# Will this change to a Trainium2 kernel pass its check?

The kernel runs 3 model parts in a row (olmo, olmoed, whisper) on the 8 cores of one Trainium2 chip. It is written with Tile and Bass and kept as a source tree under src/, which a build step joins into one file. The check builds it, runs it in the instruction-level simulator with the race detector on, and compares the outputs with a reference. The source before the change passes.

## The change

~~~diff
--- a/src/olmo/stages.py
+++ b/src/olmo/stages.py
@@ -53,7 +53,7 @@
         query_or_key(k, k.bank(b, [P, CW], F32, f"k{i}"), "k", i)
     project(k, k.vps[0], "w_v", 0, range(0, 4))
     sent = send_statistics(k, 6)
-    k.stream(k.gu_loads[:5], behind=sent, depth=DEPTH)
+    k.stream(k.gu_loads[:4], behind=sent, depth=DEPTH)
     project(k, k.vps[0], "w_v", 0, range(4, KT))
     k.nc.scalar.copy(k.v[0][:], k.vps[0][:])
 def attention(k):
@@ -102,7 +102,7 @@
     o_project(k, 0, (4, 5))
     keep_warm(k, 3, 6)
     o_project(k, 1, (4, 5))
-    k.stream(k.gu_loads[5:] + k.down_loads, behind=k.ex.gate("y0"), depth=DEPTH)
+    k.stream(k.gu_loads[4:] + k.down_loads, behind=k.ex.gate("y0"), depth=DEPTH)
     x_part(k, 1, (6, 7, 4, 5))
     keep_warm_in(k, 14, k.x2ps[1, 0][:])
 def hidden(k):
--- a/src/olmoed/loads.py
+++ b/src/olmoed/loads.py
@@ -38,7 +38,7 @@
         n = 4 if x < XT - 1 else 2
         for i in range(0, 4, n):
             t = k.tile(f"wd{x}_{i}", [128, n, DT], area=area, at=at + i)
-            loads.append(Load((t, src[:, i : i + n]), piece=2048))
+            loads.append(Load((t, src[:, i : i + n])))
             for j in range(n):
                 k.wd[x, i + j] = t[:, j]
     return loads
--- a/src/olmoed/stages.py
+++ b/src/olmoed/stages.py
@@ -58,5 +58,4 @@
     gate_up_half(k, 1, wait=WAIT_UP)
     hidden(k)
     exchange_hidden(k)
-    keep_warm(k, 46, "warm")
 
--- a/src/schedule.py
+++ b/src/schedule.py
@@ -1,6 +1,7 @@
 from src.common.handover import add_halves, store, store_slots, sums_to_all, sums_to_rank0
 from src.common.isa import P
 from src.common.order import follow
+from src.common.products import keep_warm
 from src.olmo import plan as olmo_plan
 from src.olmo import stages as olmo_stages
 from src.olmo.config import D
@@ -29,12 +30,12 @@
         olmo_stages.output_projection(olmo)
         olmoed_constants(olmoed)
         heads = olmoed_loads.attention_loads(olmoed)
-        olmoed.stream([olmoed_loads.small_load(olmoed), *heads[:4]])
+        olmoed.stream([olmoed_loads.small_load(olmoed), *heads[:5]])
         olmo_stages.hidden(olmo)
         sent = olmo_stages.first_sums(olmo)
-        olmoed.stream(heads[4:5], behind=sent)
+        olmoed.stream(heads[5:6], behind=sent)
         sent = olmo_stages.first_rows(olmo, olmoed.x)
-        olmoed.stream(heads[5:] + olmoed_loads.expert_loads(olmoed), behind=sent)
+        olmoed.stream(heads[6:] + olmoed_loads.expert_loads(olmoed), behind=sent)
         olmoed_plan.receive(olmoed, olmo)
         olmoed_stages.prepare(olmoed)
         olmoed_stages.attention(olmoed)
@@ -52,6 +53,7 @@
     return sums
 def run_olmoed(olmo, olmoed, whisper, sums):
     overflow(olmoed)
+    keep_warm(olmoed, 40, "warm")
     with olmoed.ex.phase(olmoed_plan.SUMS, sums):
         vector_tiles(whisper)
         whisper.stream(whisper_loads.first_loads(whisper))
--- a/src/whisper/cross_kv.py
+++ b/src/whisper/cross_kv.py
@@ -7,8 +7,8 @@
 class CrossKV:
     def __init__(self, k):
         self.k, self.fill, self.n, self.keys_done, self.tiles = k, k.fill, 0, False, 0
-        self.memT = k.tile("memT", [128, KT, KEYS], area="later")
-        self.KTp = k.tile("KTp", [128, 3, KEYS], area="later")
+        self.memT = k.tile("memT", [128, KT, KEYS], area="later", at=44)
+        self.KTp = k.tile("KTp", [128, 3, KEYS], area="later", at=59)
         k.nc.gpsimd.memset(self.KTp[0:64, 2, :], 0.0)
         unit = {"T": self.mem_tiles, "K": self.keys, "H": self.last_head_keys, "V": self.values}
         for what in PLAN["kv_order"].split():
@@ -36,7 +36,7 @@
         k, nc, frames = self.k, self.k.nc, self.frames(half)
         if i == 0:
             self.fill.flush()
-            self.kp = [k.bank((("k0", "k1"), ("k2", "t0"))[half][p], name="k_ps") for p in range(2)]
+            self.kp = [k.bank((("k0", "k1"), ("k2", "k1"))[half][p], name="k_ps") for p in range(2)]
         for p, ps in enumerate(self.kp):
             weight = k.w_ck[:, i, 128 * p:128 * p + 128]
             nc.tensor.matmul(ps[:, 0:384], weight, self.memT[:, i, frames], start=(i == 0), stop=(i == KT - 1))
--- a/src/whisper/loads.py
+++ b/src/whisper/loads.py
@@ -16,22 +16,19 @@
     return [(t, out, src[lo:hi, :, :]) for out, lo, hi in cuts]
 def first_loads(k):
     k.maps("mem_raw")
-    return [Load(*gb_parts(k, "a"), *row_parts(k, "b_k", "b_v", "b_q", "b_o"))]
+    small = Load(*gb_parts(k, "a"), *row_parts(k, "b_k", "b_v", "b_q", "b_o"), *vbias_parts(k))
+    piece = PLAN["piece"]
+    return [small, audio(k, (0, 1), piece), audio(k, (2, 3), piece), weight(k, "w_ck", piece), audio(k, (4, 5), piece)]
 def input_loads(k):
     return [
         weight(k, "w_k"),
         weight(k, "w_v"),
         weight(k, "w_q"),
-        Load(*gb_parts(k, "cm"), *row_parts(k, "b_cq", "b_co", "b_down"), *vbias_parts(k)),
-        weight(k, "w_ck"),
-        audio(k, (0,)),
-        audio(k, (1,)),
-        audio(k, (2,)),
+        Load(*gb_parts(k, "cm"), *row_parts(k, "b_cq", "b_co", "b_down")),
         Load(*out_parts(k, "w_o")),
-        audio(k, (3, 4), piece=PLAN["piece"]),
     ]
 def query_loads(k):
-    return [audio(k, (5,), piece=PLAN["piece"]), weight(k, "w_cq", piece=PLAN["piece"])]
+    return [weight(k, "w_cq", piece=PLAN["piece"])]
 def value_loads(k):
     t, src = k.tile("w_up", [128, KT, HID], area="later"), by_partition(k.ins["w_up"])
     up = [(t, t[:, i:i + 2, :], src[:, i:i + 2, :]) for i in range(0, KT, 2)]
--- a/src/whisper/plan.py
+++ b/src/whisper/plan.py
@@ -29,8 +29,8 @@
     sets=("mix", "x1", "maxima", "outputs", "mixA", "mixB", "x2", "down0", "down1", "rows"),
 )
 PLAN = {
-    "warm0": 33, "warm_a": 3, "qkvw": 4, "e3w": 14, "e4w": 17, "e5w": 2, "ln_m": 4,
-    "e1": 10, "e2": 21, "ln_c": 3, "cq": 2, "per_pair": 2,
+    "warm0": 6, "warm_a": 3, "qkvw": 4, "e3w": 14, "e4w": 17, "e5w": 2, "ln_m": 4,
+    "e0": 22, "e1": 4, "e2": 6, "ln_c": 3, "cq": 2, "per_pair": 2,
     "rescale_at": 5,
     "piece": 1280,
     "kv_order": "T00 T01 T10 T11 T20 T21 K00 T30 K01 T31 K02 K03 T40 K04 T41 K05 K06 T50 K07 T51 K08 K09 "
--- a/src/whisper/stages.py
+++ b/src/whisper/stages.py
@@ -27,13 +27,15 @@
 def start(k):
     k.fill = Fill()
     k.gb_a = gain_bias_evac(k, "a", gain_bias_rows(k, "a", "k0"))[0]
+    k.kv = CrossKV(k)
+    k.fill.emit(PLAN["e0"])
+    k.fill.flush()
     keep_warm(k, PLAN["warm0"], "S1")
 def first_norm(k):
     hT = ln_input(k)
     copy_x_own(k)
     return hT
 def self_attention_half(k, hT):
-    k.kv = CrossKV(k)
     keep_warm(k, PLAN["warm_a"], "S1")
     qkv = project_qkv(k, hT)
     keep_warm(k, PLAN["qkvw"], "S1", 256)
~~~

## Review

The diff moves the CrossKV construction into start(k) in src/whisper/stages.py, ahead of the layer norm, and emits 22 units there. This look reads that file: what stands between start, first_norm and self_attention_half, and which banks and tiles do these functions name?

~~~text
$ cat -n src/whisper/stages.py | sed -n '1,80p'
1	from src.common.order import Fill
2	from src.common.place import Side
3	from src.common.products import keep_warm
4	from src.whisper.config import HALF, T
5	from src.whisper.cross_attn import cross_attention, cross_maxima, cross_output, cross_queries
6	from src.whisper.cross_kv import CrossKV
7	from src.whisper.layernorm import ln_gathered, ln_input
8	from src.whisper.loads import down_loads, query_loads, value_loads
9	from src.whisper.masks import build_perm, copy_x_own, finish_masks
10	from src.whisper.mlp import mlp
11	from src.whisper.plan import PHASE, PLAN
12	from src.whisper.self_attn import project_qkv, self_attention, self_output
13	from src.whisper.vectors import gain_bias_evac, gain_bias_rows
14	def receive_buffers(k):
15	    shared = PHASE.tiles(k)
16	    for t, n in ((k.recs_f, 3), (k.recmA, 1), (k.recmB, 2)):
17	        k.nc.gpsimd.memset(t[:, 8 * n * HALF:], 0.0)
18	    k.recs = k.recs_f[:, 0:24 * HALF].rearrange("p (r c) -> p r c", r=8)
19	    k.recd = (k.recd0[:], k.recd1[:])
20	    k.nc.gpsimd.memset(k.recf[:, 1:], 0.0)
21	    return shared
22	def prepare(k):
23	    k.maps("gates")
24	    k.side = Side(k, "const")
25	    build_perm(k)
26	    finish_masks(k)
27	def start(k):
28	    k.fill = Fill()
29	    k.gb_a = gain_bias_evac(k, "a", gain_bias_rows(k, "a", "k0"))[0]
30	    keep_warm(k, PLAN["warm0"], "S1")
31	def first_norm(k):
32	    hT = ln_input(k)
33	    copy_x_own(k)
34	    return hT
35	def self_attention_half(k, hT):
36	    k.kv = CrossKV(k)
37	    keep_warm(k, PLAN["warm_a"], "S1")
38	    qkv = project_qkv(k, hT)
39	    keep_warm(k, PLAN["qkvw"], "S1", 256)
40	    self_attention(k, *qkv)
41	    k.stream(query_loads(k), behind=k.gates["mix"])
42	    k.fill.emit(PLAN["e1"])
43	    self_output(k)
44	    k.fill.emit(PLAN["e2"])
45	def cross_attention_half(k):
46	    hT = ln_gathered(k, k.rec1, k.gb_c, k.perm[:], "c")
47	    k.stream(value_loads(k), behind=k.gates["ln_c"])
48	    cross_queries(k, hT)
49	    diag = cross_maxima(k)
50	    k.stream(down_loads(k), behind=k.gates["maxima"])
51	    cross_attention(k, diag)
52	    cross_output(k)
53	def last_norm(k):
54	    k.hT_m = ln_gathered(k, k.rec2, k.gb_m, k.c.ident[0:T, 0:T], "m")
55	def last_product(k):
56	    mlp(k, k.hT_m)
~~~

The last look showed start at lines 27-30 holding a new Fill, the gain rows and the warm products, with bank "k0" named for the rows, and CrossKV built later at line 36. This look opens src/whisper/cross_kv.py, a file of the diff: which tiles and banks does each unit use?

~~~text
$ cat -n src/whisper/cross_kv.py | sed -n '1,80p'
1	from src.common.isa import AF, BF
2	from src.common.order import apart
3	from src.common.products import contract, copies, transposes
4	from src.whisper.config import GH, KEYS, KT
5	from src.whisper.plan import PLAN
6	from src.whisper.vectors import vbias_columns
7	class CrossKV:
8	    def __init__(self, k):
9	        self.k, self.fill, self.n, self.keys_done, self.tiles = k, k.fill, 0, False, 0
10	        self.memT = k.tile("memT", [128, KT, KEYS], area="later")
11	        self.KTp = k.tile("KTp", [128, 3, KEYS], area="later")
12	        k.nc.gpsimd.memset(self.KTp[0:64, 2, :], 0.0)
13	        unit = {"T": self.mem_tiles, "K": self.keys, "H": self.last_head_keys, "V": self.values}
14	        for what in PLAN["kv_order"].split():
15	            self.fill.add(unit[what[0]], int(what[1]), int(what[2:] or 0))
16	    def need_keys(self):
17	        while not self.keys_done:
18	            self.fill.emit(1)
19	        self.fill.flush()
20	    def need_values(self, t):
21	        while self.tiles <= t:
22	            self.fill.emit(1)
23	        if self.tiles == t + 1:
24	            self.fill.flush()
25	    def frames(self, half):
26	        return slice(384 * half, 384 * half + 384)
27	    def mem_tiles(self, t, half):
28	        k = self.k
29	        at = f"k{(2 * t + half) % 3}" if t < 3 else f"S{t % 2}{'ab'[half]}"
30	        ps = k.bank(at, [128, 5, 128], BF, "memT_ps")
31	        transposes(k, ps, [k.mem_raw[t][:, 5 * half + i::KT] for i in range(5)])
32	        self.fill.flush()
33	        [copy] = copies(k, "DA"[half])
34	        self.fill.later(copy, self.memT[:, 5 * half:5 * half + 5, 128 * t:128 * t + 128], ps[:])
35	    def keys(self, half, i):
36	        k, nc, frames = self.k, self.k.nc, self.frames(half)
37	        if i == 0:
38	            self.fill.flush()
39	            self.kp = [k.bank((("k0", "k1"), ("k2", "t0"))[half][p], name="k_ps") for p in range(2)]
40	        for p, ps in enumerate(self.kp):
41	            weight = k.w_ck[:, i, 128 * p:128 * p + 128]
42	            nc.tensor.matmul(ps[:, 0:384], weight, self.memT[:, i, frames], start=(i == 0), stop=(i == KT - 1))
43	        if i == KT - 1:
44	            if half == 0:
45	                vbias_columns(k, "t0")
46	            for p, ps in enumerate(self.kp):
47	                self.fill.later(nc.scalar.activation, self.KTp[:, p, frames], ps[:, 0:384], AF.Identity, bias=k.vb[:, p:p + 1])
48	    def last_head_keys(self, first, _):
49	        k, nc = self.k, self.k.nc
50	        if first == 0:
51	            self.k4 = k.bank("k0", name="k4_ps")
52	        for i in (first, first + 1):
53	            for half in range(2):
54	                out, frames = self.k4[64 * half:64 * half + 64, 0:384], self.memT[:, i, self.frames(half)]
55	                nc.tensor.matmul(out, k.w_ck[:, i, 256:320], frames, start=(i == 0), stop=(i == KT - 1))
56	        if first == KT - 2:
57	            self.keys_done = True
58	            for half in range(2):
59	                rows = slice(64 * half, 64 * half + 64)
60	                dst = self.KTp[64:128, 2, self.frames(half)]
61	                self.fill.later(nc.scalar.activation, dst, self.k4[rows, 0:384], AF.Identity, bias=k.vb[rows, 2:3])
62	    def values(self, t, part):
63	        k = self.k
64	        if part == 0:
65	            self.fill.flush()
66	            self.n += 1
67	            self.vp = k.bank(f"k{self.n % 2}", name="v_ps")
68	        ps, steps = self.vp, range(5 * part, 5 * part + 5)
69	        contract(k, ps[:, 0:320], lambda i: self.memT[:, i, 128 * t:128 * t + 128], lambda i: k.w_cv[:, i, :], steps, part == 0, part == 1)
70	        if part == 1:
71	            self.tiles += 1
72	            [copy] = copies(k, PLAN["v_evac"][t])
73	            self.fill.later(self.store_values, copy, t, ps)
74	    def store_values(self, copy, t, ps):
75	        evac = copy(self.k.Vaug[:, t, :, 0:64], ps[:, 0:320].rearrange("p (h d) -> p h d", h=GH))
76	        apart(self.k, evac, self.k.ones_fill[t], "values and ones are alternating columns, which Tile takes as one span")
~~~

The first look did show that start lies before first_norm and that "k0" holds the gain rows. This look, from the plan hunk of the diff, opens src/whisper/plan.py: how are the areas, banks and phases laid out, and what is the full kv_order of units?

~~~text
$ cat -n src/whisper/plan.py | sed -n '1,60p'
1	from src.common.arena import Span
2	from src.common.exchange import Phase
3	from src.common.isa import F32
4	from src.whisper.config import COLS, GH, HALF, PAD, T
5	AREAS = {
6	    "early": Span("mid", 0, 64),
7	    "later": Span("low"),
8	    "act": Span("turn", 12),
9	    "act_m": Span("turn", 0, 8),
10	    "x": Span("turn", 8, 4),
11	    "const": Span("rest", 4, 4),
12	    "act_c": Span("rest", 8, 14),
13	    "recv": Span("rest", 23.75),
14	}
15	EARLY = ("w_k", "w_v", "w_q", "w_ck", "w_cq", "w_o")
16	BANK = {"k0": 0, "k1": 1, "k2": 2, "t0": 3, "S0": 4, "S0a": 4, "S0b": 5, "S1": 6, "S1a": 6, "S1b": 7}
17	PHASE = Phase(
18	    "recv",
19	    {
20	        **{name: ([128, n * (8 * HALF + PAD)],) for name, n in (("recs_f", 3), ("recmA", 1), ("recmB", 2))},
21	        "rec1": ([T, 8, 86], F32),
22	        "mrec": ([T, GH], F32),
23	        "orec": ([128, GH, HALF],),
24	        "rec2": ([T, 8, 86], F32),
25	        "recd0": ([T, 8, COLS // 2],),
26	        "recd1": ([T, 8, COLS // 2],),
27	        "recf": ([T, 8, COLS],),
28	    },
29	    sets=("mix", "x1", "maxima", "outputs", "mixA", "mixB", "x2", "down0", "down1", "rows"),
30	)
31	PLAN = {
32	    "warm0": 33, "warm_a": 3, "qkvw": 4, "e3w": 14, "e4w": 17, "e5w": 2, "ln_m": 4,
33	    "e1": 10, "e2": 21, "ln_c": 3, "cq": 2, "per_pair": 2,
34	    "rescale_at": 5,
35	    "piece": 1280,
36	    "kv_order": "T00 T01 T10 T11 T20 T21 K00 T30 K01 T31 K02 K03 T40 K04 T41 K05 K06 T50 K07 T51 K08 K09 "
37	                "K10 K11 K12 K13 K14 K15 K16 K17 K18 K19 H0 H2 H4 H6 H8 "
38	                "V00 V01 V10 V11 V20 V21 V30 V31 V40 V41 V50 V51",
39	    "v_evac": "AAADDD",
40	}
~~~

Those lines showed that 22 units run through K09, using banks k0 to k2, S0a to S1b and, by vbias_columns, t0. Hazards named: an evacuation in Fill left behind its bank's reuse, memory of early CrossKV tiles, and load order. This look reads the Fill that line 1 of src/whisper/stages.py imports: when does it release evacuations, and what ordering does it add?

~~~text
$ cat -n src/common/order.py | sed -n '1,75p'
1	from concourse import mybir
2	class Pipeline:
3	    def __init__(self, k, name, *hops):
4	        self.sems = {h: k.tc.alloc_semaphore(f"{name}_{h}") for h in hops}
5	        self.count, self.done = dict.fromkeys(hops, 0), {}
6	        self.section = k.tc.tile_critical(name=name, done=self.done)
7	    def __enter__(self):
8	        self.section.__enter__()
9	        return self
10	    def __exit__(self, *error):
11	        for hop, n in self.count.items():
12	            self.done.setdefault((self.sems[hop], n), [])
13	        return self.section.__exit__(*error)
14	    def signal(self, hop, instruction, tiles=()):
15	        instruction.then_inc(self.sems[hop], 1)
16	        self.count[hop] += 1
17	        if tiles:
18	            self.done[self.sems[hop], self.count[hop]] = list(tiles)
19	    def wait(self, engine, hop, count=None):
20	        engine.wait_ge(self.sems[hop], self.count[hop] if count is None else count)
21	class Fill:
22	    def __init__(self):
23	        self.units, self.late = [], []
24	    def add(self, fn, *args):
25	        self.units.append((fn, args))
26	    def emit(self, n):
27	        for _ in range(min(n, len(self.units))):
28	            fn, args = self.units.pop(0)
29	            fn(*args)
30	    def drain(self):
31	        self.emit(len(self.units))
32	        self.flush()
33	    def later(self, fn, *args, **how):
34	        self.late.append((fn, args, how))
35	    def flush(self):
36	        while self.late:
37	            fn, args, how = self.late.pop(0)
38	            fn(*args, **how)
39	def follow(tc, later, earlier, why):
40	    sync = mybir.DependencyInfo(mybir.DependencyClass.Sync, mybir.DependencyReason.DATA)
41	    tc.add_manual_dep(later, earlier.ins.name, sync, reason=why)
42	def apart(k, a, b, why):
43	    k.tc.declare_no_dep(a.ins, b.ins, reason=why)
~~~

The file src/whisper/cross_kv.py showed that memT is written from early on and that line 12 zeroes one part of KTp, [0:64, 2, :]. This look, from the schedule hunk of the diff, reads src/schedule.py: where does start stand?

~~~text
$ cat -n src/schedule.py | sed -n '14,93p'
14	from src.whisper import plan as whisper_plan
15	from src.whisper import stages as whisper_stages
16	from src.whisper.config import T as TEXT
17	from src.whisper.masks import fills_on_pool, masks_on_pool
18	from src.whisper.vectors import vector_tiles
19	def run(olmo, olmoed, whisper):
20	    olmoed.tile("x", [P, D], area="x")
21	    sums = run_olmo(olmo, olmoed, whisper)
22	    run_olmoed(olmo, olmoed, whisper, sums)
23	    run_whisper(olmo, olmoed, whisper)
24	def run_olmo(olmo, olmoed, whisper):
25	    with olmo.ex.phase(olmo_plan.PHASE, [*olmo_plan.PHASE.tiles(olmo), olmoed.x]):
26	        olmo_stages.start(olmo)
27	        olmo_stages.queries_keys_values(olmo)
28	        olmo_stages.attention(olmo)
29	        olmo_stages.output_projection(olmo)
30	        olmoed_constants(olmoed)
31	        heads = olmoed_loads.attention_loads(olmoed)
32	        olmoed.stream([olmoed_loads.small_load(olmoed), *heads[:4]])
33	        olmo_stages.hidden(olmo)
34	        sent = olmo_stages.first_sums(olmo)
35	        olmoed.stream(heads[4:5], behind=sent)
36	        sent = olmo_stages.first_rows(olmo, olmoed.x)
37	        olmoed.stream(heads[5:] + olmoed_loads.expert_loads(olmoed), behind=sent)
38	        olmoed_plan.receive(olmoed, olmo)
39	        olmoed_stages.prepare(olmoed)
40	        olmoed_stages.attention(olmoed)
41	        olmoed_stages.partial_rows(olmoed)
42	        olmoed_stages.routing(olmoed)
43	        olmoed.stream(olmoed_loads.late_expert_loads(olmoed))
44	        olmoed_stages.finished_rows(olmoed)
45	        olmo_stages.last_rows(olmo)
46	        olmoed.stream(olmoed_loads.down_loads(olmoed, range(5)))
47	        masks_on_pool(whisper)
48	        sums = olmoed_plan.SUMS.tiles(olmoed)
49	        olmoed.nc.gpsimd.memset(olmoed.halves[TEXT:, 1:], 0.0)
50	        olmoed_stages.experts(olmoed)
51	        whisper_stages.prepare(whisper)
52	    return sums
53	def run_olmoed(olmo, olmoed, whisper, sums):
54	    overflow(olmoed)
55	    with olmoed.ex.phase(olmoed_plan.SUMS, sums):
56	        vector_tiles(whisper)
57	        whisper.stream(whisper_loads.first_loads(whisper))
58	        down(olmoed)
59	        sums_to_all(olmoed, olmoed.y, olmoed.halves, TEXT)
60	        fills_on_pool(whisper)
61	        sent = olmoed.ex.let_go(olmoed.y[0:1, 0:1])
62	        whisper.stream(whisper_loads.input_loads(whisper), behind=sent)
63	        whisper_stages.start(whisper)
64	        whisper.tile("x", [P, D], area="x")
65	        add_halves(olmoed, olmoed.halves, whisper.x, range(3), slice(0, TEXT))
66	        sums_to_rank0(olmoed, olmoed.y, olmoed.halves, TEXT)
67	def run_whisper(olmo, olmoed, whisper):
68	    with whisper.ex.phase(whisper_plan.PHASE, whisper_stages.receive_buffers(whisper)):
69	        hT = whisper_stages.first_norm(whisper)
70	        add_halves(olmoed, olmoed.halves, whisper.x, (3,), slice(0, TEXT))
71	        add_halves(olmoed, olmoed.halves, whisper.x, range(4), slice(TEXT, P))
72	        whisper_stages.self_attention_half(whisper, hT)
73	        whisper_stages.cross_attention_half(whisper)
74	        whisper_stages.last_norm(whisper)
75	        stores = [
76	            store(olmo, olmo.out[0:P, :], olmoed.x[:], whisper.nc.sync),
77	            store_slots(olmo, olmo.out[P:, :], olmo.out_all, whisper.nc.sync),
78	            store(olmoed, olmoed.out[:, :], whisper.x[:], whisper.nc.sync),
79	        ]
80	        follow(whisper.tc, stores[0].ins, whisper.gates["ln_m"], "stores behind an exchange")
81	        whisper_stages.last_product(whisper)
82	    store(whisper, whisper.out[:, :], whisper.recf[:].rearrange("t r c -> t (r c)"), whisper.nc.sync)
~~~

The plan showed area "later" as the Span "low" and "early" as Span("mid", 0, 64). This look, from the loads hunk of the diff, reads src/whisper/loads.py: which area does each tile have?

~~~text
$ cat -n src/whisper/loads.py | sed -n '1,60p'
1	from src.common.stream import Load, by_partition, weight_load
2	from src.whisper.config import COLS, D, HID, KT
3	from src.whisper.plan import EARLY, PLAN
4	from src.whisper.vectors import gb_parts, row_parts, vbias_parts
5	def weight(k, name, piece=None):
6	    return weight_load(k, name, "early" if name in EARLY else "later", piece)
7	def audio(k, tiles, piece=None):
8	    for t in tiles:
9	        k.mem_raw[t] = k.tile(f"mem_raw{t}", [128, D], area="early")
10	    return Load(*((k.mem_raw[t], k.ins["mem"][128 * t:128 * t + 128, :]) for t in tiles), piece=piece)
11	def out_parts(k, name):
12	    src = k.ins[name][:, :].rearrange("(g c) n -> c g n", g=4)
13	    t = k.tile(name, [128, 4, 3, COLS], area="early" if name in EARLY else "later")
14	    k.nc.gpsimd.memset(t[64:128, :, 2, :], 0.0)
15	    cuts = ((t[:, :, 0, :], 0, 128), (t[:, :, 1, :], 128, 256), (t[0:64, :, 2, :], 256, 320))
16	    return [(t, out, src[lo:hi, :, :]) for out, lo, hi in cuts]
17	def first_loads(k):
18	    k.maps("mem_raw")
19	    return [Load(*gb_parts(k, "a"), *row_parts(k, "b_k", "b_v", "b_q", "b_o"))]
20	def input_loads(k):
21	    return [
22	        weight(k, "w_k"),
23	        weight(k, "w_v"),
24	        weight(k, "w_q"),
25	        Load(*gb_parts(k, "cm"), *row_parts(k, "b_cq", "b_co", "b_down"), *vbias_parts(k)),
26	        weight(k, "w_ck"),
27	        audio(k, (0,)),
28	        audio(k, (1,)),
29	        audio(k, (2,)),
30	        Load(*out_parts(k, "w_o")),
31	        audio(k, (3, 4), piece=PLAN["piece"]),
32	    ]
33	def query_loads(k):
34	    return [audio(k, (5,), piece=PLAN["piece"]), weight(k, "w_cq", piece=PLAN["piece"])]
35	def value_loads(k):
36	    t, src = k.tile("w_up", [128, KT, HID], area="later"), by_partition(k.ins["w_up"])
37	    up = [(t, t[:, i:i + 2, :], src[:, i:i + 2, :]) for i in range(0, KT, 2)]
38	    return [weight(k, "w_cv"), Load(*up, *out_parts(k, "w_co"))]
39	def down_loads(k):
40	    k.w_down = [k.tile(f"w_down{j}", [128, D], area="later") for j in range(5)]
41	    return [Load(*((t, k.ins["w_down"][128 * j:128 * j + 128, :]) for j, t in enumerate(k.w_down)))]
~~~

Fill releases evacuations in flush (order.py lines 33-38), which cross_kv.py calls in each T unit after its transposes, at K00 and K10, at part 0 of a V unit, and in need_keys and need_values. By the terms 22 + 4 + 6 = 32, K19 ends "e2" with two evacuations of k2 and k1 held. This look reads src/whisper/layernorm.py, imported by stages.py line 7: does the norm take k1 or k2 before a flush?

~~~text
$ cat -n src/whisper/layernorm.py | sed -n '1,80p'
1	from src.common.isa import AF, ALU, BF, F32
2	from src.common.norms import inv_rms
3	from src.common.products import keep_warm, transposes
4	from src.whisper.config import COLS, D, EPS, KT, PAD, T
5	from src.whisper.plan import PLAN
6	EVAC = (("D", (0, 1, 2)), ("A", (3, 4)), ("D", (5, 6, 7)), ("A", (8, 9)))
7	READY = (0, 3, 1, 4, 2, 5, 8, 6, 9, 7)
8	def rstd_of(k, mv, tag):
9	    rstd = k.tile("rstd_" + tag, [T, 1], F32, "const")
10	    inv_rms(k, rstd[:], mv[:, 1:2], EPS)
11	    return rstd
12	def transpose_h(k, h, gb, perm, tag):
13	    nc, (gain, bias) = k.nc, gb
14	    flat = k.tile("hT_" + tag, [128, KT * T + PAD], area="act_m" if tag == "m" else "act")
15	    nc.gpsimd.memset(flat[:, KT * T:], 0.0)
16	    hT = flat[:, 0:KT * T].rearrange("p (k t) -> p k t", k=KT)
17	    views = []
18	    for (_, ks), at in zip(EVAC, ("S0a", "S1a", "S0b", "S1b")):
19	        ps = k.bank(at, [128, len(ks), T], BF, f"tr_{tag}{at}")
20	        views.append(ps)
21	        transposes(k, ps, [h[:, i::KT] for i in ks], perm)
22	    if tag == "c":
23	        k.fill.emit(PLAN["ln_c"])
24	    if tag == "m":
25	        keep_warm(k, PLAN["ln_m"], "t0")
26	    for (eng, ks), ps in zip(EVAC, views):
27	        for n, i in enumerate(ks):
28	            if eng == "D":
29	                nc.vector.tensor_scalar(hT[:, i, :], ps[:, n, :], gain[:, i:i + 1], bias[:, i:i + 1], ALU.mult, ALU.add)
30	            else:
31	                nc.scalar.activation(hT[:, i, :], ps[:, n, :], AF.Identity, bias=bias[:, i:i + 1], scale=gain[:, i:i + 1])
32	    return flat, hT
33	def ln_input(k):
34	    v, x = k.nc.vector, k.x[0:T, 0:D]
35	    st, mv = k.tile("st_a", [T, 4, 6], F32, "const"), k.tile("mv_a", [T, 2], F32, "const")
36	    for i in range(4):
37	        v.bn_stats(st[:, i, :], x[:, 320 * i:320 * (i + 1)])
38	    v.bn_aggr(mv[:], st[:])
39	    rstd = rstd_of(k, mv, "a")
40	    h = k.tile("h_a", [T, D], area="act")
41	    v.tensor_scalar(h[:], x, mv[:, 0:1], rstd[:], ALU.subtract, ALU.mult)
42	    return transpose_h(k, h, k.gb_a, k.perm[:], "a")
43	def residual_payload(k, ps, tag):
44	    pay = k.tile("pay_" + tag, [T, 86], F32, "act_m")
45	    pb = pay[:].bitcast(BF)[:, 0:COLS]
46	    k.nc.vector.tensor_copy(pb, ps)
47	    k.nc.vector.bn_stats(pay[:, 80:86], pb)
48	    return pay
49	def split_residual(k, x, tag):
50	    xb, rest = k.tile("xb_" + tag, [T, COLS], area="act_m"), k.tile("xr_" + tag, [T, COLS], F32, "act_m")
51	    k.nc.gpsimd.tensor_copy(xb[:], x[:])
52	    k.nc.gpsimd.tensor_tensor(rest[:], x[:], xb[:], ALU.subtract)
53	    return xb, rest
54	def ln_gathered(k, rec, gb, perm, tag):
55	    v = k.nc.vector
56	    mv = k.tile("mv_" + tag, [T, 2], F32, "const")
57	    k.gates["ln_" + tag] = v.bn_aggr(mv[:], rec[:, :, 80:86])
58	    rstd = rstd_of(k, mv, tag)
59	    x = rec[:].bitcast(BF)[:, :, 0:COLS]
60	    h = k.tile("h_" + tag, [T, D], area="act_m" if tag == "m" else "act")
61	    v.tensor_scalar(h[:].rearrange("t (r c) -> t r c", r=8), x, mv[:, 0:1], rstd[:], ALU.subtract, ALU.mult)
62	    return transpose_h(k, h, gb, perm, tag)
~~~

The loads file, with EARLY from the plan, showed w_k, w_v, w_q, w_o, w_ck, w_cq and mem_raw in "early". Banks named at the diff's Fill calls must be followed. This look lists, across src/whisper, the bank names, fill calls and flushes: what takes k0, k1, k2 or t0 between e1 and the values?

~~~text
$ grep -rnE 'k\.bank\(|fill\.|need_(keys|values)|"k[012]"|"t0"|later\(' src/whisper
src/whisper/cross_attn.py:12:    qps = k.bank("S0a", name="q_ps")
src/whisper/cross_attn.py:20:    k.fill.emit(PLAN["cq"])
src/whisper/cross_attn.py:26:    k.kv.need_keys()
src/whisper/cross_attn.py:30:        S = {s: k.bank(f"S{s}", [128, 2, 512], name="sc_ps") for s in heads}
src/whisper/cross_attn.py:38:        k.fill.emit(PLAN["per_pair"])
src/whisper/cross_attn.py:52:    ps = k.bank("t0", name="a_ps")
src/whisper/cross_attn.py:60:    ol = k.bank("k2", name="ol_ps")
src/whisper/cross_attn.py:63:        st = k.bank(("S0a", "S0b", "S1a", "S1b")[t % 4], name="st_ps")
src/whisper/cross_attn.py:70:        k.kv.need_values(t)
src/whisper/cross_attn.py:76:        k.fill.emit(1)
src/whisper/cross_attn.py:87:    k.fill.drain()
src/whisper/cross_attn.py:109:    yps = k.bank("t0", name="y2_ps")
src/whisper/cross_attn.py:122:    keep_warm(k, PLAN["e4w"], "k0")
src/whisper/stages.py:29:    k.gb_a = gain_bias_evac(k, "a", gain_bias_rows(k, "a", "k0"))[0]
src/whisper/stages.py:42:    k.fill.emit(PLAN["e1"])
src/whisper/stages.py:44:    k.fill.emit(PLAN["e2"])
src/whisper/cross_kv.py:15:            self.fill.add(unit[what[0]], int(what[1]), int(what[2:] or 0))
src/whisper/cross_kv.py:16:    def need_keys(self):
src/whisper/cross_kv.py:18:            self.fill.emit(1)
src/whisper/cross_kv.py:19:        self.fill.flush()
src/whisper/cross_kv.py:20:    def need_values(self, t):
src/whisper/cross_kv.py:22:            self.fill.emit(1)
src/whisper/cross_kv.py:24:            self.fill.flush()
src/whisper/cross_kv.py:30:        ps = k.bank(at, [128, 5, 128], BF, "memT_ps")
src/whisper/cross_kv.py:32:        self.fill.flush()
src/whisper/cross_kv.py:34:        self.fill.later(copy, self.memT[:, 5 * half:5 * half + 5, 128 * t:128 * t + 128], ps[:])
src/whisper/cross_kv.py:38:            self.fill.flush()
src/whisper/cross_kv.py:39:            self.kp = [k.bank((("k0", "k1"), ("k2", "t0"))[half][p], name="k_ps") for p in range(2)]
src/whisper/cross_kv.py:45:                vbias_columns(k, "t0")
src/whisper/cross_kv.py:47:                self.fill.later(nc.scalar.activation, self.KTp[:, p, frames], ps[:, 0:384], AF.Identity, bias=k.vb[:, p:p + 1])
src/whisper/cross_kv.py:51:            self.k4 = k.bank("k0", name="k4_ps")
src/whisper/cross_kv.py:61:                self.fill.later(nc.scalar.activation, dst, self.k4[rows, 0:384], AF.Identity, bias=k.vb[rows, 2:3])
src/whisper/cross_kv.py:65:            self.fill.flush()
src/whisper/cross_kv.py:67:            self.vp = k.bank(f"k{self.n % 2}", name="v_ps")
src/whisper/cross_kv.py:73:            self.fill.later(self.store_values, copy, t, ps)
src/whisper/mlp.py:10:    keep_warm(k, PLAN["e5w"], "k0")
src/whisper/mlp.py:11:    ps = k.bank("t0", name="sum_ps")
src/whisper/mlp.py:19:    U = [k.bank(at, name="up_ps") for at in ("k0", "k1", "k2", "t0")]
src/whisper/mlp.py:35:        sums = [k.bank(b, [128, 4, COLS // 2], name="dn_ps") for b in at]
src/whisper/plan.py:16:BANK = {"k0": 0, "k1": 1, "k2": 2, "t0": 3, "S0": 4, "S0a": 4, "S0b": 5, "S1": 6, "S1a": 6, "S1b": 7}
(51 lines in all)
~~~

schedule.py showed start at line 63 still inside the Olmoed SUMS phase, and the memory of the early CrossKV tiles as open. This look searches src for spans, areas and explicit offsets: which of them lie in "low" and in "mid"?

~~~text
$ grep -rnE 'Span\(|area=|at=' src
src/olmoed/down.py:10:    dns = [k.tile(f"dn{n}", [128, DT], area="late") for n in range(2)]
src/olmoed/down.py:34:    k.tile("y", [T, DT], area="late")
src/olmoed/down.py:39:    rows = k.tile("last_rows", [128, 4, 128], area="tail", at=0)
src/olmoed/down.py:46:    out = k.tile("last_by_token", [128, 4, T], area="tail", at=1)
src/olmoed/experts.py:10:    k.hT = [k.tile(f"hT{n}", [128, 4, XC * CAP], area="late") for n in range(4)]
src/olmoed/experts.py:24:    sum_squares(k, k.rstd2[:], k.x2, k.tile("sq_junk2", [T, D], area="tail", at=0)[:])
src/olmoed/experts.py:27:    nc.scalar.copy(out=k.tile("x2_cols", [T, DT], area="cols")[:], in_=k.x2[:, of_member(k, DT, TEAM)])
src/olmoed/experts.py:46:    act, hid = k.tile("act", [128, F], F32, "late"), k.tile("hid", [128, F], area="late")
src/olmoed/experts.py:54:    k.tile("hidT", [128, 4, 128], area="late")
src/olmoed/routing.py:6:    mask = k.tile("mask", [T, n], area="early")
src/olmoed/routing.py:13:    take = k.tile("take_all", [T, n, CAP], area="early")
src/olmoed/routing.py:16:    nc.vector.tensor_copy(out=k.tile("take", [T, XC * CAP], area="slots")[:], in_=own)
src/olmoed/routing.py:20:    put, blocks = k.tile("put", [128, TEAM, T], area="slots"), [flat[:, r * 128 : (r + 1) * 128] for r in range(TEAM)]
src/olmoed/routing.py:24:    mask = k.tile("count_mask", [16, 8 * X], area="early")
src/olmoed/overflow.py:12:    k.tile("over", [T, DT], area="slots")
src/olmoed/overflow.py:20:    stage = [k.tile(f"over_w{i}", [128, 8, F], area="over_a") for i in range(2)]
src/olmoed/overflow.py:21:    team = k.tile("over_team", [128, TEAM, 4, T], area="over_a")
src/olmoed/overflow.py:27:            k.ex.swap(k.over_every[:], hidT[:].rearrange("p k t -> p (k t)"), "over", repeat=GATHER)
src/olmoed/overflow.py:39:    hT = k.tile("over_hT", [128, KT, T], area="over_b")
src/olmoed/overflow.py:46:    sum_squares(k, rstd[:], k.x2, k.tile("over_junk", [T, D], area="over_b")[:])
src/olmoed/overflow.py:62:    act, hid = k.tile("over_act", [T, F], F32, "over_b"), k.tile("over_hid", [T, F], area="over_b")
src/olmoed/overflow.py:67:    hidT = k.tile("over_hidT", [128, 4, T], area="over_b")
src/olmoed/constants.py:8:    diagonal(g, k.tile("half_ident", [128, 128], area="const")[:], 0.5)
src/olmoed/constants.py:9:    triangle(g, k.tile("before", [128, 128], area="const")[:], 1.0, 0.0, lower=False, strict=True)
src/olmoed/constants.py:16:    g.memset(k.tile("rowsel", [128, TR, STEP], area="const")[:], 0.0)
src/olmoed/constants.py:18:    g.memset(k.tile("own", [128, TR, STEP], area="const")[:], 0.0)
src/olmoed/plan.py:7:    "low": Span("low"),
src/olmoed/plan.py:8:    "mid": Span("mid"),
src/olmoed/plan.py:9:    "attn": Span("high"),
src/olmoed/plan.py:10:    "high": Span("high", over=("attn",)),
src/olmoed/plan.py:11:    "const": Span("const", 5.75, 2.25),
src/olmoed/plan.py:12:    "early": Span("mid", 0, 16, over=("mid",)),
src/olmoed/plan.py:13:    "xT": Span("turn", 0, 4),
src/olmoed/plan.py:14:    "junk": Span("turn", 12, 4),
src/olmoed/plan.py:15:    "rows": Span("turn", 20, 4),
src/olmoed/plan.py:16:    "hidden": Span("turn", 0, 8, over=("xT",)),
src/olmoed/plan.py:17:    "over_a": Span("mid", 0, 20, over=("mid", "early")),
src/olmoed/plan.py:18:    "over_c": Span("mid", 20, 8, over=("mid",)),
src/olmoed/plan.py:19:    "tail": Span("turn", 8, 4),
src/olmoed/plan.py:20:    "turn": Span("turn", 12, over=("junk", "rows")),
(165 lines in all)
~~~

The norm takes S0a to S1b and its "ln_c" call adds H units on k0; cross_attn.py line 26 flushes before t0 and k2. Moving audio and w_ck into first_loads puts them ahead of down(olmoed) at schedule.py line 58. From the diff's hunk in src/olmoed/loads.py: what decides where the wd tiles that down reads lie?

~~~text
$ cat -n src/olmoed/loads.py | sed -n '1,60p'
1	from src.common.rope import angle_load
2	from src.common.stream import Load, as_row, by_partition
3	from src.olmoed.config import D, DC, DT, HL, X, XC, XT
4	from src.olmoed.plan import DOWN_AT, GATE_UP_AT
5	def small_load(k):
6	    ins = k.ins
7	    k.maps("w", "wd")
8	    k.tile("g_a_rows", [16, 2, 8, 8], area="rows")
9	    k.tile("gate_rows", [16, 8, X], area="rows")
10	    k.tile("g_m_rows", [16, 4, 8, 4], area="rows")
11	    k.tile("gqk_row", [1, 2, DC], area="rows")
12	    return Load(
13	        (k.g_a_rows, ins["g_a"].rearrange("(h a j f) -> a h j f", h=2, a=16, j=8)),
14	        *angle_load(k, "rows", 1).parts,
15	        (k.gate_rows, ins["gates"].rearrange("(a j) f -> a j f", a=16)),
16	        *((k.gqk_row, k.gqk_row[:, i], as_row(ins[g])) for i, g in enumerate(("g_qn", "g_kn"))),
17	        (k.g_m_rows, ins["g_m"].rearrange("(b a j f) -> a b j f", b=4, a=16, j=8)),
18	    )
19	def block_loads(k, tiles, src, area, at=None, step=0):
20	    out = []
21	    for n, name in enumerate(tiles):
22	        shape = list(src.shape)[1:]
23	        out.append(Load((k.tile(name, shape, area=area, at=None if at is None else at + step * n), src[n])))
24	    return out
25	def gate_up_loads(k, c, name, experts=range(XC)):
26	    loads = []
27	    for e in experts:
28	        src = k.ins[name][e].rearrange("(b p j) f -> b p j f", b=4, j=4)[2 * c : 2 * c + 2]
29	        tiles = [f"{name}{e}_{2 * c + h}" for h in range(2)]
30	        loads += block_loads(k, tiles, src, *GATE_UP_AT[name, c][e], 4)
31	        k.w |= {(name, e, 2 * c + h): getattr(k, t) for h, t in enumerate(tiles)}
32	    return loads
33	def down_loads(k, xs):
34	    loads = []
35	    for x in xs:
36	        area, at = DOWN_AT[x]
37	        src = by_partition(k.ins["w_down"][x])
38	        n = 4 if x < XT - 1 else 2
39	        for i in range(0, 4, n):
40	            t = k.tile(f"wd{x}_{i}", [128, n, DT], area=area, at=at + i)
41	            loads.append(Load((t, src[:, i : i + n]), piece=2048))
42	            for j in range(n):
43	                k.wd[x, i + j] = t[:, j]
44	    return loads
45	def head_loads(k, name):
46	    tiles = [f"{name}_{h}" for h in range(2)]
47	    loads = block_loads(k, tiles, k.ins[name].rearrange("(h p i) n -> h p i n", h=2, i=8), "attn")
48	    setattr(k, name, [getattr(k, t)[:, i] for t in tiles for i in range(8)])
49	    return loads
50	def out_loads(k):
51	    k.w_o = [k.tile(f"w_o{h}", [128, D], area="attn") for h in range(HL)]
52	    return [Load((t, k.ins["w_o"][128 * h : 128 * h + 128, :])) for h, t in enumerate(k.w_o)]
53	def attention_loads(k):
54	    return [x for n in ("w_q", "w_k", "w_v") for x in head_loads(k, n)] + out_loads(k)
55	def expert_loads(k):
56	    return gate_up_loads(k, 0, "w_gate") + gate_up_loads(k, 0, "w_up") + gate_up_loads(k, 1, "w_gate", (0, 1))
57	def late_expert_loads(k):
58	    return gate_up_loads(k, 1, "w_gate", (2, 3)) + gate_up_loads(k, 1, "w_up")
~~~

The bank list was cut at 40 of 51 lines and did not show self_attn. Units K10 to K13 in "e1" hold k2 and k1 open across self_output, where formerly k0 and k1 were held. This look opens that file, imported by stages.py line 12: which banks does self_output take?

~~~text
$ cat -n src/whisper/self_attn.py | sed -n '1,80p'
1	from src.common.exchange import GATHER
2	from src.common.isa import ALU, F32, bcast_lead, bcast_mid
3	from src.common.products import contract
4	from src.common.softmax import exponents, inverse_ln, row_max
5	from src.whisper.config import COLS, GH, HALF, KT, PAIR_AT, T
6	from src.whisper.layernorm import residual_payload, split_residual
7	from src.whisper.vectors import gain_bias_evac, gain_bias_rows, open_with_bias
8	def project_qkv(k, hTs):
9	    nc, (flat, hT) = k.nc, hTs
10	    k_ps, v_ps = k.bank("S0a", name="k_s_ps"), k.bank("S0b", name="v_s_ps")
11	    pk = k_ps[:, 0:3 * T].rearrange("p (a t) -> p a t", a=3)
12	    q_ps = k.bank("t0", name="q_s_ps")
13	    pq = q_ps[:, 0:3 * HALF].rearrange("p (a t) -> p a t", a=3)
14	    def proj(ps, n, w, t):
15	        for p, at in enumerate(PAIR_AT):
16	            nc.tensor.matmul(ps[:, p, :], k.row[n][:, at:at + 128], k.c.ones[0:1, 0:t], start=True, stop=False)
17	            contract(k, ps[:, p, :], lambda i: w[:, i, at:at + 128], lambda i: hT[:, i, 0:t], range(KT), first=False)
18	    kT = k.tile("kT", [128, 3, T], area="act")
19	    v = k.tile("v", [T, GH + 1, 64], area="act")
20	    nc.gpsimd.memset(v[:, GH, :], 0.0)
21	    proj(pk, "b_k", k.w_k, T)
22	    nc.scalar.copy(kT[:], pk[:])
23	    open_with_bias(k, v_ps[:, 0:320], "b_v")
24	    contract(k, v_ps[:, 0:320], lambda i: flat[:, T * i:T * i + 128], lambda i: k.w_v[:, i, :], range(KT), first=False)
25	    nc.scalar.copy(v[:, 0:GH, :], v_ps[0:T, 0:320].rearrange("t (h d) -> t h d", h=GH))
26	    proj(pq, "b_q", k.w_q, HALF)
27	    nc.vector.tensor_scalar(k.QBs[64:128, :, 1, :], pq[64:128, :, :], 0.125, None, ALU.mult)
28	    nc.scalar.mul(k.QBs[0:64, 0:2, 0, :], pq[0:64, 0:2, :], 0.125)
29	    return kT, v
30	def diagonals(k, ident, x, name):
31	    n = x.shape[0]
32	    d = k.tile(name, [n, GH, n], area="act")
33	    k.nc.vector.tensor_tensor(d[:], bcast_lead(ident, GH), bcast_mid(x[:], n), ALU.mult)
34	    return d
35	def head_at(h):
36	    return (h // 2, h % 2) if h < 4 else (2, 1)
37	def self_attention(k, kT, v):
38	    nc, QB, ident, ones = k.nc, k.QBs, k.c.ident, k.c.ones
39	    s_ps, t_ps = k.bank("S1a", name="sa_ps"), k.bank("S1b", name="st_s_ps")
40	    s5 = s_ps[0:HALF, 0:GH * T].rearrange("q (h k) -> q h k", h=GH)
41	    nc.tensor.matmul(s5[:], ident[0:HALF, 0:HALF], bcast_lead(k.maskq[:], GH), start=True, stop=False)
42	    for h in range(GH):
43	        p, s = head_at(h)
44	        nc.tensor.matmul(s5[:, h, :], QB[:, p, s, :], kT[:, p, :], start=False, stop=(h == GH - 1))
45	    gb = gain_bias_rows(k, "cm", "k1")
46	    nm = k.tile("nm_s", [HALF, GH], F32, "const")
47	    row_max(k, nm[:], s5[:])
48	    diag = diagonals(k, ident[0:HALF, 0:HALF], nm, "diag_s")
49	    k.gb_c, k.gb_m = gain_bias_evac(k, "cm", gb)
50	    tq = GH * HALF
51	    t5 = t_ps[0:T, 0:tq]
52	    nc.tensor.matmul(t5.rearrange("k (h q) -> k h q", h=GH), ident[0:T, 0:T], bcast_lead(k.maskk[:], GH), start=True, stop=False)
53	    for p in range(3):
54	        q = QB[:, p, p // 2:, :].rearrange("d s t -> d (s t)")
55	        nc.tensor.matmul(t5[:, 2 * HALF * p:min(2 * HALF * (p + 1), tq)], kT[:, p, :], q, start=False, stop=False)
56	    nc.tensor.matmul(t5, ones[0:HALF, 0:T], diag[:].rearrange("q h t -> q (h t)"), start=False, stop=True)
57	    pT = k.tile("pT_s", [T, GH, HALF], area="act")
58	    exponents(k, pT[:], t5.rearrange("k (h q) -> k h q", h=GH))
59	    O, L = k.bank("S0a", [128, 3, HALF], name="o_s_ps"), k.bank("S0b", [128, 3, HALF], name="l_s_ps")
60	    def per_head(dst, src):
61	        for h in range(GH):
62	            lo, n = 64 * (h % 2), (1 if h < 4 else 2)
63	            nc.tensor.matmul(dst[lo:lo + 64 * n, h // 2, :], src(h, n), pT[:, h, :], start=True, stop=True)
64	    rl = k.tile("rl_s", [128, 3, HALF], F32, "act")
65	    per_head(L, lambda h, n: ones[0:T, 0:64 * n])
66	    inverse = inverse_ln(k, rl[:], L[:])
67	    next(inverse)
68	    per_head(O, lambda h, n: v[:, h:h + n, :].rearrange("t h d -> t (h d)"))
69	    next(inverse)
70	    k.gates["mix"] = nc.vector.tensor_tensor(k.mix[:].rearrange("p t b -> p b t"), O[:], rl[:], ALU.mult)
71	    k.ex.swap(k.recs, k.mix[:].rearrange("p t b -> p (t b)"), "mix", repeat=GATHER)
72	def self_output(k):
73	    nc = k.nc
74	    yps = k.bank("t0", name="y1_ps")
75	    y, at = yps[:, 0:COLS], [(g, b) for g in range(4) for b in range(3)]
76	    open_with_bias(k, y, "b_o")
77	    nc.tensor.matmul(y, k.c.ident[0:T, :], k.x_own[:], start=False, stop=False)
78	    mixT = lambda i: k.recs_f[:, 288 * at[i][0] + at[i][1]:288 * at[i][0] + at[i][1] + 3 * 127 + 1:3]
79	    contract(k, y, mixT, lambda i: k.w_o[:, *at[i], :], range(len(at)), first=False)
80	    pay = residual_payload(k, yps[0:T, 0:COLS], "1")
~~~

The offsets in plan.py (Span "mid", 0, 64 and Span "low") need their rules: memT is asked at 44 and KTp at 59. The plan imports Span from src/common/arena.py. This look reads it: how large is "low", and what do fixed offsets do to the running offset?

~~~text
$ cat -n src/common/arena.py | sed -n '1,80p'
1	from itertools import combinations, cycle
2	from typing import NamedTuple
3	from concourse import mybir
4	from src.common.isa import BF, F32, PSUM
5	KIB = 1024
6	ZONES = {"low": (0, 64), "mid": (64, 32), "high": (96, 32), "turn": (128, 32), "const": (160, 8), "rest": (168, 39.75)}
7	BANK_BYTES = 2048
8	class Span(NamedTuple):
9	    zone: str
10	    lo: float = 0
11	    size: float | None = None
12	    over: tuple = ()
13	    def range(self):
14	        start, whole = ZONES[self.zone]
15	        first = int((start + self.lo) * KIB)
16	        return first, first + int((whole - self.lo if self.size is None else self.size) * KIB)
17	def check_areas(layer, spans):
18	    for m, n in combinations(spans, 2):
19	        (a, b), (c, d) = spans[m].range(), spans[n].range()
20	        assert b <= c or d <= a or m in spans[n].over or n in spans[m].over, f"{layer}: areas {m} and {n} share bytes"
21	class Area:
22	    def __init__(self, pool, name, span):
23	        self.pool, self.name, self.places = pool, name, {}
24	        self.lo, self.hi = span.range()
25	        self.next = self.lo
26	    def tile(self, name, shape, dtype=BF, at=None):
27	        size = mybir.dt.size(dtype)
28	        for n in shape[1:]:
29	            size *= n
30	        size = -(-size // 32) * 32
31	        if at is not None:
32	            offset = self.lo + int(at * KIB)
33	        else:
34	            offset, room = self.places.setdefault(name, (self.next, size))
35	            assert size <= room, f"{name}: the first tile of this name was smaller"
36	            self.next = max(self.next, offset + room)
37	        assert self.lo <= offset and offset + size <= self.hi, f"{name}: area {self.name} is {offset + size - self.hi} bytes too small"
38	        return self.pool.tile(shape, dtype, name=name, tag=f"{name}_{offset}", offset=offset)
39	class Arena:
40	    def __init__(self, tc, stack):
41	        self.sbuf = stack.enter_context(tc.tile_pool(name="arena", bufs=1))
42	        self.psum = stack.enter_context(tc.tile_pool(name="banks", bufs=1, space=PSUM))
43	    def areas(self, layer, spans):
44	        check_areas(layer, spans)
45	        return {name: Area(self.sbuf, f"{layer}.{name}", span) for name, span in spans.items()}
46	    def bank(self, i, shape, dtype=F32, name="ps"):
47	        return self.psum.tile(shape, dtype, name=f"{name}_b{i}", tag=f"{name}_b{i}", offset=BANK_BYTES * i)
48	class Banks:
49	    def __init__(self, arena, names, turn):
50	        self.arena, self.names, self.turn = arena, names, cycle(turn)
51	    def tile(self, at, shape, dtype=F32, name="ps"):
52	        return self.arena.bank(self.names.get(at, at), shape, dtype, name)
53	    def next(self, shape, dtype=F32):
54	        return self.arena.bank(next(self.turn), shape, dtype)
~~~

self_output takes t0 (self_attn.py line 74), not k1 or k2, and arena.py shows "low" as 64 KiB, fixed offsets leaving the running offset alone. src/olmoed/loads.py showed that DOWN_AT decides the wd places, but not its values, so sharing with "mid" stays open, as does Olmo's use of "high" for the earlier head loads. Does the changed kernel pass the check?

## Verdict

1. The change builds CrossKV in start, emits 22 units (T00 to K09) there, and loads audio and w_ck before down(olmoed).
2. Held evacuations weigh most. T30 to T51 use S0a to S1b (cross_kv.py line 29, plan.py line 16), banks that transpose_h takes again (layernorm.py line 18). Fill defers their copies (order.py lines 33-38). The new flush in start emits T51's copy and both K09 activations before keep_warm and ln_input, so this closes.
3. With 22 + 4 + 6 = 32 units, K10 to K19 hold k2 and k1 across self_output, which takes t0 (self_attn.py line 74). gain_bias_rows takes k1 at line 45, before K10. The K19 evacuations stay held during ln_gathered, which takes S banks, with H units on k0; need_keys flushes (cross_attn.py line 26) before a_ps takes t0 and ol_ps takes k2 (lines 52, 60). Closed.
4. memT at 44 takes 10 x 768 x 2 bytes = 15 KiB and ends at 59, where KTp takes 4.5 KiB, to 63.5 of 64 (arena.py line 6). Closed between these two.
5. Open: DOWN_AT, the span of the "late" area of y, which sums_to_rank0 reads after start, any "later" tiles outside the files read, and Olmo's tiles in "high" under the fifth head load were not read. The offset 44 likely avoids what is live.
6. The likely outcome is that the kernel passes.

Forecast: passes.

## The check

~~~text
tile_stack_olmo_olmoed_whisper.py: 49 modules, 2283 lines
Relative error of output 0 in the simulator: 4.606e-03
Relative error of output 1 in the simulator: 5.827e-03
Relative error of output 2 in the simulator: 6.940e-03
1 passed
~~~

## What the pass rests on

The run passed, with relative errors up to 6.940e-03. The safety likely rests on the new flush in start, ahead of S1b in transpose_h and k1 in gain_bias_rows. Offsets for overlapping tiles are given through the pool's tile call in arena.py. This look searches Tile for released tiles: how does it treat an access to a tile whose bytes a later tile has taken?

~~~text
$ grep -rnE 'released|overlap|stale|evict|waiting for tile slot|use.after' lib/concourse/tile.py
(library or docs, not printed)
~~~

This look, from the flush hunk in src/whisper/stages.py, reads that file as it now stands: where does the flush line in start stand?

~~~text
$ cat -n src/whisper/stages.py | sed -n '26,48p'
26	    finish_masks(k)
27	def start(k):
28	    k.fill = Fill()
29	    k.gb_a = gain_bias_evac(k, "a", gain_bias_rows(k, "a", "k0"))[0]
30	    k.kv = CrossKV(k)
31	    k.fill.emit(PLAN["e0"])
32	    k.fill.flush()
33	    keep_warm(k, PLAN["warm0"], "S1")
34	def first_norm(k):
35	    hT = ln_input(k)
36	    copy_x_own(k)
37	    return hT
38	def self_attention_half(k, hT):
39	    keep_warm(k, PLAN["warm_a"], "S1")
40	    qkv = project_qkv(k, hT)
41	    keep_warm(k, PLAN["qkvw"], "S1", 256)
42	    self_attention(k, *qkv)
43	    k.stream(query_loads(k), behind=k.gates["mix"])
44	    k.fill.emit(PLAN["e1"])
45	    self_output(k)
46	    k.fill.emit(PLAN["e2"])
47	def cross_attention_half(k):
48	    hT = ln_gathered(k, k.rec1, k.gb_c, k.perm[:], "c")
~~~

Line 32 of stages.py is the flush, the only one in the printed lines 26-48. The search in lib/concourse/tile.py pointed to line 2724, a release test on a pool, but did not show the rule for replaced tiles. This look searches the libraries: where is the release of a tile slot tied to a later tile?

~~~text
$ grep -rnE 'potentially conflicting|tile_release|release_tile|def release|auto.?release|_released|after (its|the) release' lib/concourse
(library or docs, not printed)
~~~

The search did not show how a late reader is treated; a slot that waits for its last reader is likely. This patch removes only the new flush: does the kernel fail with the copy of T51 left behind the norm?

The flush after the 22 units puts the held readers into program order before their PSUM banks are taken again: the copy of T51 out of S1b, and both K09 activations out of k0 and k1. Without it they stay in Fill until K10 flushes. transpose_h then asks for S1b, and gain_bias_rows for k1, while the old tiles still have readers that stand later in the program. The new tile's slot likely waits for those readers, which stand behind instructions that need the new tile, so the build should find a deadlock.

~~~diff
--- a/src/whisper/stages.py
+++ b/src/whisper/stages.py
@@ -29,7 +29,6 @@
     k.gb_a = gain_bias_evac(k, "a", gain_bias_rows(k, "a", "k0"))[0]
     k.kv = CrossKV(k)
     k.fill.emit(PLAN["e0"])
-    k.fill.flush()
     keep_warm(k, PLAN["warm0"], "S1")
 def first_norm(k):
     hT = ln_input(k)
~~~

A deadlock at the build is likely: Tile's scheduler should stop on a tile slot in PSUM, most likely bank 7 (S1b) for the transposes of ln_input, whose earlier memT_ps tile has its copy only when K10 flushes.

~~~text
tile_stack_olmo_olmoed_whisper.py: 49 modules, 2282 lines
E   concourse.bass_interp.DeadlockException: Deadlock detected!
E   Tile tr_aS1b_b7_3511 (needed by I-3512, InstMatmult from src/common/products.py:17) is waiting for a slot of tag 'tr_aS1b_b7' (without tag= or offset=, a tile's tag is its name) of pool 'banks' (bufs=1); live tiles on the bytes of that tag's free slots: memT_ps_b7_3312.
E   If tiles on the same bytes must be live at the same time, give one of them other bytes, for example with offset= or a larger ring window.
Core 0 deadlocked waiting for tile slot tr_aS1b_b7_3511 (space=PSUM, bytes=262144, tag=Some("tr_aS1b_b7_banks_98")) in I-3512
(cores stuck: [0]; every core's waits and its program are in check.log)
1 failed
~~~

## Why

In src/whisper/stages.py, start emits 22 units, through K09, then flushes Fill. That puts the held copy of T51 out of S1b, bank 7, ahead of the transposes of ln_input, which take S1b again. By 02-tile.md, an SBUF or PSUM tile placed with offset=, where auto_bufs does not choose the addresses, has its first write wait for the last use of the earlier-written tiles on those bytes. With only the flush removed, the copy stood behind those transposes, and Tile's scheduler stopped at the build: tr_aS1b_b7_3511 waited while memT_ps_b7_3312 was live. The runs do not isolate k1 or the offsets 44 and 59. In these runs the kernel held where no copy out of S1b was pending in Fill when the norm's transposes took that bank, and failed where one was.

Read before the verdict: src/whisper/stages.py:1-80, src/whisper/cross_kv.py:1-80, src/whisper/plan.py:1-60, src/common/order.py:1-75, src/schedule.py:14-93, src/whisper/loads.py:1-60, src/whisper/layernorm.py:1-80, src/olmoed/loads.py:1-60, src/whisper/self_attn.py:1-80, src/common/arena.py:1-80.
